# Will this change to a Trainium2 kernel pass its check?

The kernel runs 3 model parts in a row (eva02, sana, gemma270) on the 8 cores of one Trainium2 chip. It is written with Tile and Bass and kept as a source tree under src/, which a build step joins into one file. The check builds it, runs it in the instruction-level simulator with the race detector on, and compares the outputs with a reference. The source before the change passes.

## The change

~~~diff
--- a/src/eva02/attend.py
+++ b/src/eva02/attend.py
@@ -88,11 +88,12 @@
         scores(m, L, s + 1)
         if tile == 1:
             rope.combine(m, L, "q", 1, peaks.next_bank(L), m.act)
-        if tile + 2 < TILES:
-            peaks.half(m, L, tile + 2, 1)
         values(m, L, s)
         if tile + 1 < TILES:
             peaks.move(m, L, tile + 1, SUMS, False, m.act if tile < 6 else m.dve)
+        if tile + 2 < TILES:
+            peaks.half(m, L, tile + 2, 1)
+        if tile + 1 < TILES:
             scores(m, L, s + 2)
         if tile == 6:
             turn_mix(m, L, cols, (0, 1, 2, 3, 4, 5), 4, m.dve)
--- a/src/eva02/norm_in.py
+++ b/src/eva02/norm_in.py
@@ -3,7 +3,7 @@
 from src.eva02 import config as C
 OP = mybir.AluOpType
 ACT = mybir.ActivationFunctionType
-PIECES = 4
+PIECES = 2
 EACH = C.KT // PIECES
 def moments(m, L):
     v, dve = m.nc.vector, m.dve
@@ -28,9 +28,11 @@
             inst = m.nc.tensor.transpose(out[:, j * 128 : (j + 1) * 128], L.z0[:, EACH * c + j : C.D : 8], m.const["eye"])
         done.append(m.pe.mark(inst))
     L.h_at = []
-    for c, lane in zip(range(PIECES), (m.dve, m.act, m.dve, m.act)):
-        lane.wait(strided.strided_at)
-        pieces = [(j * 128, L.mine[:, c, j * 128 : (j + 1) * 128], strided.gain(EACH * c + j), strided.shift(EACH * c + j)) for j in range(EACH)]
-        marks = turn.out_scaled(m, lane, c, pieces, done[c])
-        L.h_at.append(m.exchange.spread(f"h{c}", L.hT[:, c, :, :], L.mine[:, c, :], [marks[-1]], repeat="R p c -> S p R c"))
+    for c in range(PIECES):
+        marks = []
+        for lane, js in ((m.dve, range(0, EACH // 2)), (m.act, range(EACH // 2, EACH))):
+            lane.wait(strided.strided_at)
+            pieces = [(j * 128, L.mine[:, c, j * 128 : (j + 1) * 128], strided.gain(EACH * c + j), strided.shift(EACH * c + j)) for j in js]
+            marks += turn.out_scaled(m, lane, c, pieces, done[c])[-1:]
+        L.h_at.append(m.exchange.spread(f"h{c}", L.hT[:, c, :, :], L.mine[:, c, :], marks, repeat="R p c -> S p R c"))
 
--- a/src/eva02/plan.py
+++ b/src/eva02/plan.py
@@ -4,13 +4,13 @@
 class Plan:
     def __init__(self, m):
         s, place = m.sbuf, m.sbuf.place
-        self.hT = place("e_hT", [128, 4, C.CORES, 256], BF16, "early", 17408)
+        self.hT = place("e_hT", [128, 2, C.CORES, 512], BF16, "early", 17408)
         w = Shelf(s, "e", "work")
         self.cosT = w.put("cosT", [128, C.TOKENS], BF16)
         self.sinT = w.put("sinT", [128, C.TOKENS], BF16)
         self.raw = {"q": w.put("qb", [128, C.TOKENS], BF16), "k": w.put("kb", [128, C.TOKENS], BF16)}
         self.t = w.put("t", [128, 3, 2, 512], BF16)
-        self.mine = w.put("mine", [128, 4, 256], BF16)
+        self.mine = w.put("mine", [128, 2, 512], BF16)
         self.arm = {"q": w.put("qa", [128, C.TOKENS], BF16), "k": w.put("ka", [128, C.TOKENS], BF16)}
         self.peaks = w.put("peaks", [128, C.TOKENS], BF16)
         self.spread = w.put("spread", [128, 8, 128], BF16)
--- a/src/eva02/project.py
+++ b/src/eva02/project.py
@@ -5,6 +5,7 @@
 OP = mybir.AluOpType
 def trade(m, L):
     L.recv_at = m.exchange.spread("mix", L.recv, L.mixT, L.mixT_at, rearrange="R p (S t) -> S p R t")
+    m.stream.hold("e_down0", L.recv_at)
     warm.keep(m, 6, 6, *L.mixT_at)
 def project(m, L, rows):
     marks = []
--- a/src/schedule.py
+++ b/src/schedule.py
@@ -60,7 +60,6 @@
         m.preload("Silu")
         m.stream.issue(upto="e_up2")
         load_cache(m, G, "k", [])
-        m.stream.issue(upto=m.stream.loads[14].name)
         project.trade(m, E)
         scols.turn(3)
         gcols.turn(4)
~~~

## Review

The diff alters hT and mine, the use of turn.out_scaled and the place of peaks.half, adds a new stream.hold on e_down0, and drops one stream.issue. Which lines of src/ name these tiles and calls, and who reads hT and h_at?

~~~text
$ grep -rnE 'hT\b|h_at\b|\.mine\b|out_scaled|\.hold\(|def hold|def issue|stream\.issue|peaks\.half|recv_at|PIECES|e_down0' src
src/sana/mix.py:12:    m.stream.hold("s_up2", L.state_at)
src/sana/norm_in.py:14:        m, L.m1, L.y0, L.z, L.hT, pieces, lambda k: cols.col("sana_g_a", k), lambda k: cols.col("sana_b_a", k), [(0, 8)]
src/sana/project.py:27:    L.h2T_at = turn.normalized(m, L.m2, L.x1, L.z, L.hT, pieces, lambda k: cols.col("sana_g_m", k), lambda k: cols.col("sana_b_m", k))
src/sana/project.py:28:    L.peer_at = m.exchange.to_peer("s_hT", L.hT_peer, L.hT, [L.h2T_at[5], L.h2T_at[8]])
src/sana/plan.py:11:        self.hT = w.put("hT", [128, C.KT, 128], BF16)
src/sana/ffn.py:10:    for g, tokens in enumerate((L.hT, L.hT_peer)):
src/sana/qkv.py:10:    done = dense.group(m, BANKS[n] + c, C.CHUNK, lambda k: L.hT[:, k, :], lambda k: w[:, k, :], range(C.KT), bias, lambda k: L.hT_at[k])
src/sana/qkv.py:41:        done = dense.turned(m, c, lambda k, t: w[:, k, t * 128 : (t + 1) * 128], lambda k: L.hT[:, k, :], range(3), range(C.KT))
src/schedule.py:55:        m.sp.wait(hello, E.h_at[-1])
src/schedule.py:61:        m.stream.issue(upto="e_up2")
src/schedule.py:63:        m.stream.issue(upto=m.stream.loads[14].name)
src/schedule.py:70:        load_cache(m, G, "v", [E.recv_at, *E.early_free])
src/schedule.py:71:        m.stream.issue(upto="s_up0")
src/schedule.py:82:        m.stream.issue()
src/common/turn.py:12:def out_scaled(m, lane, bank, pieces, after):
src/common/turn.py:38:        got = out_scaled(m, lane, bank, [(i * 128, out[:, k, :], scale(k), bias(k)) for i, k in places], turned)
src/common/stream.py:45:    def hold(self, name, *marks):
src/common/stream.py:47:    def issue(self, upto=None):
src/gemma270/qkv.py:13:    L.h_at = m.dve.mark(v.tensor_tensor(L.h, ps[:, :, order.LAST], tables.one_plus(L, 0, 2), OP.mult))
src/gemma270/qkv.py:20:    m.pe.wait(L.h_at)
src/eva02/tokens.py:8:    m.stream.issue(upto="e_qkv")
src/eva02/norm_in.py:6:PIECES = 4
src/eva02/norm_in.py:7:EACH = C.KT // PIECES
src/eva02/norm_in.py:24:    for c in range(PIECES):
src/eva02/norm_in.py:30:    L.h_at = []
src/eva02/norm_in.py:31:    for c, lane in zip(range(PIECES), (m.dve, m.act, m.dve, m.act)):
src/eva02/norm_in.py:33:        pieces = [(j * 128, L.mine[:, c, j * 128 : (j + 1) * 128], strided.gain(EACH * c + j), strided.shift(EACH * c + j)) for j in range(EACH)]
src/eva02/norm_in.py:34:        marks = turn.out_scaled(m, lane, c, pieces, done[c])
src/eva02/norm_in.py:35:        L.h_at.append(m.exchange.spread(f"h{c}", L.hT[:, c, :, :], L.mine[:, c, :], [marks[-1]], repeat="R p c -> S p R c"))
src/eva02/layer.py:11:        m.dve.mark(m.nc.vector.memset(L.zhT[0 : C.OLD, g, C.HID_KT - 1, :], 0.0))
src/eva02/layer.py:41:    L.zh_at, L.zhT_at = {}, {}
src/eva02/layer.py:50:    m.stream.hold("s_o0", part_at)
src/eva02/project.py:7:    L.recv_at = m.exchange.spread("mix", L.recv, L.mixT, L.mixT_at, rearrange="R p (S t) -> S p R t")
src/eva02/project.py:15:        marks.append(dense.group(m, half, 512, lambda k: L.recv[:, k, :], lambda k: views[k // 3][:, k % 3, cols], range(8), bias, lambda k: L.recv_at))
src/eva02/plan.py:7:        self.hT = place("e_hT", [128, 4, C.CORES, 256], BF16, "early", 17408)
src/eva02/plan.py:13:        self.mine = w.put("mine", [128, 4, 256], BF16)
src/eva02/plan.py:41:        self.zhT = f.put("zhT", [128, 2, C.HID_KT, 128], BF16)
src/eva02/ffn.py:43:        marks.append(dense.group(m, base + half, 512, lambda k: L.zhT[:, g, k, :], rhs, range(C.HID_KT), bias, lambda k: L.zhT_at[g][k]))
src/eva02/attend.py:66:    peaks.half(m, L, 1, 0, (4, 5))
src/eva02/attend.py:69:    peaks.half(m, L, 1, 1, (0, 1))
(53 lines in all)
~~~

The list was cut at 40 of 53 lines: it showed the hT writer at src/eva02/norm_in.py:35, turn.out_scaled at src/common/turn.py:12 and hold at src/common/stream.py:45, but no eva02 reader of hT. Which eva02 lines read hT or h_at, and which lines place and wait for peaks.half?

~~~text
$ grep -rnE 'L\.hT\b|L\.h_at|h_at\[|hT\[|\.mine|peaks\.|early_free|def (half|move|next_bank|values|scores|combine)|w\.put|place\(' src/eva02
src/eva02/norm_in.py:30:    L.h_at = []
src/eva02/norm_in.py:33:        pieces = [(j * 128, L.mine[:, c, j * 128 : (j + 1) * 128], strided.gain(EACH * c + j), strided.shift(EACH * c + j)) for j in range(EACH)]
src/eva02/norm_in.py:35:        L.h_at.append(m.exchange.spread(f"h{c}", L.hT[:, c, :, :], L.mine[:, c, :], [marks[-1]], repeat="R p c -> S p R c"))
src/eva02/layer.py:11:        m.dve.mark(m.nc.vector.memset(L.zhT[0 : C.OLD, g, C.HID_KT - 1, :], 0.0))
src/eva02/rope.py:28:def combine(m, L, n, g, bank, lane):
src/eva02/plan.py:7:        self.hT = place("e_hT", [128, 4, C.CORES, 256], BF16, "early", 17408)
src/eva02/plan.py:9:        self.cosT = w.put("cosT", [128, C.TOKENS], BF16)
src/eva02/plan.py:10:        self.sinT = w.put("sinT", [128, C.TOKENS], BF16)
src/eva02/plan.py:11:        self.raw = {"q": w.put("qb", [128, C.TOKENS], BF16), "k": w.put("kb", [128, C.TOKENS], BF16)}
src/eva02/plan.py:12:        self.t = w.put("t", [128, 3, 2, 512], BF16)
src/eva02/plan.py:13:        self.mine = w.put("mine", [128, 4, 256], BF16)
src/eva02/plan.py:14:        self.arm = {"q": w.put("qa", [128, C.TOKENS], BF16), "k": w.put("ka", [128, C.TOKENS], BF16)}
src/eva02/plan.py:15:        self.peaks = w.put("peaks", [128, C.TOKENS], BF16)
src/eva02/plan.py:16:        self.spread = w.put("spread", [128, 8, 128], BF16)
src/eva02/plan.py:17:        self.minus = w.put("minus", [128, 128], BF16)
src/eva02/plan.py:18:        self.va = w.put("va", [128, 8, 2, 66], BF16)
src/eva02/plan.py:19:        self.p = w.put("p", [128, 3, C.TOKENS], BF16)
src/eva02/plan.py:21:        self.peak = w.put("peak", [128, 8, 2, 2], FP32)
src/eva02/plan.py:22:        self.over = w.put("over", [128, 8, 2], FP32)
src/eva02/plan.py:23:        self.mix = w.put("mix", [128, 8, 128], BF16)
src/eva02/plan.py:24:        self.trig = w.put("trig", [128, 2, 8, 32], BF16)
src/eva02/plan.py:25:        self.xstats = w.put("xstats", [128, 2, 6], FP32)
src/eva02/plan.py:26:        self.mv = w.put("mv", [128, 2], FP32)
src/eva02/plan.py:27:        self.std = w.put("std", [128, 1], FP32)
src/eva02/plan.py:28:        self.rstd = w.put("rstd", [128, 1], FP32)
src/eva02/plan.py:30:        self.mixT = place("e_mixT", [128, C.TOKENS], BF16, "work", 38464)
src/eva02/plan.py:31:        self.own = place("e_own", [128, C.D], BF16, "work", 40512)
src/eva02/peaks.py:7:def next_bank(L):
src/eva02/peaks.py:27:def half(m, L, tile, half, banks=None):
src/eva02/peaks.py:38:def move(m, L, tile, bank, fresh, lane):
src/eva02/ffn.py:43:        marks.append(dense.group(m, base + half, 512, lambda k: L.zhT[:, g, k, :], rhs, range(C.HID_KT), bias, lambda k: L.zhT_at[g][k]))
src/eva02/attend.py:7:def scores(m, L, step):
src/eva02/attend.py:17:            q, k = (L.arm[n][peaks.rows(h), :] for n in "qk")
src/eva02/attend.py:21:        row = L.peaks[peaks.rows(h), at].unsqueeze(1).to_broadcast([64, 4, 128])
src/eva02/attend.py:22:        inst = m.nc.tensor.matmul(m.psum.bank(pair + h), L.minus[peaks.rows(h), :], row, start=False, stop=True, skip_group_check=True)
src/eva02/attend.py:28:def values(m, L, step):
src/eva02/attend.py:65:    peaks.whole(m, L, 0, (0, 2))
src/eva02/attend.py:66:    peaks.half(m, L, 1, 0, (4, 5))
src/eva02/attend.py:69:    peaks.half(m, L, 1, 1, (0, 1))
src/eva02/attend.py:70:    peaks.move(m, L, 0, 4, True, m.act)
(55 lines in all)
~~~

The 40 of 55 lines shown gave attend.py's prologue (lines 65 to 70) and the plan.py shelf, but not the hT reader. The diff moves peaks.half behind values and peaks.move; which waits and banks do scores and values of attend.py use around it?

~~~text
$ cat -n src/eva02/attend.py | sed -n '1,80p'
1	from concourse import mybir
2	from src.eva02 import peaks, qkv, rope
3	OP = mybir.AluOpType
4	ACT = mybir.ActivationFunctionType
5	SUMS = 7
6	TILES = 8
7	def scores(m, L, step):
8	    tile, part = divmod(step, 2)
9	    pair = 2 * ((step + 1) % 2)
10	    at = slice(tile * 128, (tile + 1) * 128)
11	    for h in range(2):
12	        m.bank_wait(pair + h)
13	    for j in range(4):
14	        key = (4 * part + j) * 128
15	        for h in range(2):
16	            out = m.psum.bank(pair + h)[:, j * 128 : (j + 1) * 128]
17	            q, k = (L.arm[n][peaks.rows(h), :] for n in "qk")
18	            m.nc.tensor.matmul(out, k[:, key : key + 128], q[:, at], start=j == 0, stop=False, skip_group_check=True)
19	    m.pe.wait(L.row_at[tile])
20	    for h in range(2):
21	        row = L.peaks[peaks.rows(h), at].unsqueeze(1).to_broadcast([64, 4, 128])
22	        inst = m.nc.tensor.matmul(m.psum.bank(pair + h), L.minus[peaks.rows(h), :], row, start=False, stop=True, skip_group_check=True)
23	    m.act.wait(m.pe.mark(inst), L.p_free[step % 3])
24	    src = m.psum.banks(pair, 2).rearrange("p a b -> p (a b)")
25	    mark = m.act.mark(m.nc.scalar.activation(L.p[:, step % 3, :], src, ACT.Exp, bias=m.const["zero"][:, 0:1], scale=0.125))
26	    m.bank_free(mark, pair, pair + 1)
27	    L.p_at[step % 3] = mark
28	def values(m, L, step):
29	    tile, part = divmod(step, 2)
30	    m.pe.wait(L.p_at[step % 3], L.va_at, L.row_at.get(tile + 1) if part else None)
31	    if part == 0:
32	        m.bank_wait(SUMS)
33	    for j in range(4):
34	        for h in range(2):
35	            out = m.psum.bank(SUMS)[:, h * 65 : h * 65 + 65]
36	            at = h * 512 + j * 128
37	            inst = m.nc.tensor.matmul(
38	                out, L.p[:, step % 3, at : at + 128], L.va[:, 4 * part + j, h, 0:65], start=part + j + h == 0, stop=part == 1 and j == 3, skip_group_check=True
39	            )
40	    L.p_free[step % 3] = m.pe.mark(inst)
41	def divide(m, L, tile):
42	    v, dve = m.nc.vector, m.dve
43	    dve.wait(L.p_free[(2 * tile + 1) % 3])
44	    src = m.psum.bank(SUMS, 130).rearrange("p (h e) -> p h e", e=65)
45	    over = L.over[:, tile, :]
46	    dve.wait(dve.mark(v.reciprocal(over, src[:, :, 64])))
47	    out = L.mix[:, tile, :].rearrange("p (h e) -> p h e", h=2)
48	    L.mix_at[tile] = dve.mark(v.tensor_tensor(out, src[:, :, 0:64], over.unsqueeze(2).to_broadcast([128, 2, 64]), OP.mult))
49	    m.bank_free(L.mix_at[tile], SUMS)
50	def turn_mix(m, L, cols, tiles, bank, lane):
51	    m.pe.wait(*(L.mix_at[tile] for tile in tiles))
52	    m.bank_wait(bank)
53	    ps = m.psum.half_words(bank, 128 * len(tiles))
54	    for i, tile in enumerate(tiles):
55	        inst = m.nc.tensor.transpose(ps[:, i * 128 : (i + 1) * 128], L.mix[:, tile, :], m.const["eye"])
56	    lane.wait(m.pe.mark(inst))
57	    dst, bias = L.mixT[:, tiles[0] * 128 : tiles[-1] * 128 + 128], cols.col("eva02_b_v", 0)
58	    if lane is m.act:
59	        inst = m.nc.scalar.activation(dst, ps, ACT.Identity, bias=bias, scale=1.0)
60	    else:
61	        inst = m.nc.vector.tensor_scalar(dst, ps, bias, None, OP.add)
62	    L.mixT_at.append(lane.mark(inst))
63	    m.bank_free(L.mixT_at[-1], bank)
64	def run(m, L, cols):
65	    peaks.whole(m, L, 0, (0, 2))
66	    peaks.half(m, L, 1, 0, (4, 5))
67	    qkv.project(m, L, [("q", 1)], cols)
68	    rope.products(m, L, "q", 1, m.pool, 0)
69	    peaks.half(m, L, 1, 1, (0, 1))
70	    peaks.move(m, L, 0, 4, True, m.act)
71	    scores(m, L, 0)
72	    for tile in (4, 5):
73	        qkv.project_v(m, L, tile)
74	    peaks.join(m, L, 1)
75	    peaks.half(m, L, 2, 0, (5, 4))
76	    for tile in (6, 7):
77	        qkv.project_v(m, L, tile)
78	    L.early_free = [L.v_done]
79	    m.stream.done("e_qkv", L.v_done)
80	    L.mixT_at = []
~~~

The 40 of 55 lines shown also pointed to half at src/eva02/peaks.py:27, move at line 38 and next_bank at line 7. The order of half and move is what the diff alters in attend.py; which banks, marks and waits do they share?

~~~text
$ cat -n src/eva02/peaks.py | sed -n '1,60p'
1	from concourse import mybir
2	OP = mybir.AluOpType
3	X = mybir.AxisListType.X
4	BANKS = (4, 5, 6)
5	def rows(h):
6	    return slice(64 * h, 64 * h + 64)
7	def next_bank(L):
8	    L.bank_turn = getattr(L, "bank_turn", -1) + 1
9	    return BANKS[L.bank_turn % len(BANKS)]
10	def score(m, L, tile, half, banks):
11	    m.pe.wait(L.arm_at["q", tile // 4], L.arm_at["k", half])
12	    for bank in banks:
13	        m.bank_wait(bank)
14	    for h, bank in enumerate(banks):
15	        q, k = (L.arm[n][rows(h), :] for n in "qk")
16	        inst = m.nc.tensor.matmul(m.psum.bank(bank), q[:, tile * 128 : (tile + 1) * 128], k[:, half * 512 : half * 512 + 512], start=True, stop=True)
17	    L.scored[tile, half] = m.pe.mark(inst)
18	def whole(m, L, tile, pairs):
19	    for half in range(2):
20	        score(m, L, tile, half, [pair + half for pair in pairs])
21	    m.dve.wait(L.filled)
22	    for h, pair in enumerate(pairs):
23	        m.dve.wait(L.scored[tile, 1])
24	        src = m.psum.banks(pair, 2).rearrange("p a b -> p (a b)")
25	        L.rounded[tile] = m.dve.mark(m.nc.vector.tensor_reduce(L.spread[:, tile, 64 * h : 64 * h + 1], src, X, OP.max))
26	        m.bank_free(L.rounded[tile], pair, pair + 1)
27	def half(m, L, tile, half, banks=None):
28	    banks = banks or [next_bank(L), next_bank(L)]
29	    score(m, L, tile, half, banks)
30	    for h, bank in enumerate(banks):
31	        m.dve.wait(L.scored[tile, half])
32	        L.peak_at[tile, half] = m.dve.mark(m.nc.vector.tensor_reduce(L.peak[:, tile, h, half : half + 1], m.psum.bank(bank), X, OP.max))
33	        m.bank_free(L.peak_at[tile, half], bank)
34	def join(m, L, tile):
35	    m.dve.wait(L.peak_at[tile, 1], L.filled)
36	    first, second = L.peak[:, tile, :, 0], L.peak[:, tile, :, 1]
37	    L.rounded[tile] = m.dve.mark(m.nc.vector.tensor_tensor(L.spread[:, tile, 0:128:64], first, second, OP.max))
38	def move(m, L, tile, bank, fresh, lane):
39	    m.pe.wait(L.rounded[tile], L.filled)
40	    if fresh:
41	        m.bank_wait(bank)
42	    out = m.psum.bank(bank)[:, 384:512]
43	    lane.wait(m.pe.mark(m.nc.tensor.matmul(out, L.spread[:, tile, :], m.const["eye"], start=fresh, stop=True, skip_group_check=True)))
44	    copy = m.nc.scalar.copy if lane is m.act else m.nc.vector.tensor_copy
45	    L.row_at[tile] = lane.mark(copy(L.peaks[:, tile * 128 : (tile + 1) * 128], out))
46	    if fresh:
47	        m.bank_free(L.row_at[tile], bank)
~~~

attend.py and peaks.py showed that move writes columns 384 to 512 of its bank with start=fresh (True at attend.py:70, False in the diff's call), that half takes a next_bank pair when no banks are given, and that combine at attend.py:90 of the diff also takes next_bank. The loop was not printed: which of these calls follow in lines 80 to 115?

~~~text
$ cat -n src/eva02/attend.py | sed -n '80,125p'
80	    L.mixT_at = []
81	    for tile in range(TILES):
82	        s = 2 * tile
83	        if tile:
84	            if tile + 1 < TILES:
85	                peaks.join(m, L, tile + 1)
86	            if tile + 2 < TILES:
87	                peaks.half(m, L, tile + 2, 0)
88	        scores(m, L, s + 1)
89	        if tile == 1:
90	            rope.combine(m, L, "q", 1, peaks.next_bank(L), m.act)
91	        if tile + 2 < TILES:
92	            peaks.half(m, L, tile + 2, 1)
93	        values(m, L, s)
94	        if tile + 1 < TILES:
95	            peaks.move(m, L, tile + 1, SUMS, False, m.act if tile < 6 else m.dve)
96	            scores(m, L, s + 2)
97	        if tile == 6:
98	            turn_mix(m, L, cols, (0, 1, 2, 3, 4, 5), 4, m.dve)
99	        values(m, L, s + 1)
100	        divide(m, L, tile)
101	    turn_mix(m, L, cols, (6, 7), 5, m.dve)
~~~

Lines 81 to 101 show values, move and half on banks 7, 7 and next_bank pairs, with the next_bank order unchanged. The diff now calls turn.out_scaled twice on bank c with one pair of lanes; do lines 12 to 45 of src/common/turn.py wait for, or free, that bank per call?

~~~text
$ cat -n src/common/turn.py | sed -n '1,45p'
1	from concourse import mybir
2	OP = mybir.AluOpType
3	ACT = mybir.ActivationFunctionType
4	def blocks(m, bank, sources, after=()):
5	    m.pe.wait(m.const["eye_at"], *after)
6	    m.bank_wait(bank)
7	    out = m.psum.half_words(bank)
8	    for i, src in enumerate(sources):
9	        n = src.shape[1]
10	        inst = m.nc.tensor.transpose(out[0:n, i * 128 : i * 128 + src.shape[0]], src, m.const["eye"][0 : src.shape[0], 0 : src.shape[0]])
11	    return m.pe.mark(inst)
12	def out_scaled(m, lane, bank, pieces, after):
13	    lane.wait(after)
14	    marks = []
15	    for at, dst, scale, bias, *rows in pieces:
16	        src = m.psum.half_words(bank)[rows[0] if rows else slice(0, 128), at : at + dst.shape[1]]
17	        if lane is m.act:
18	            inst = m.nc.scalar.activation(dst, src, ACT.Identity, bias=bias, scale=scale)
19	        else:
20	            inst = m.nc.vector.tensor_scalar(dst, src, scale, bias, OP.mult, OP.add)
21	        marks.append(lane.mark(inst))
22	    m.bank_free(marks[-1], bank)
23	    return marks
24	def out_plain(m, lane, dst, src, bank, after):
25	    lane.wait(after)
26	    inst = m.nc.scalar.copy(dst, src) if lane is m.act else m.nc.vector.tensor_copy(dst, src)
27	    mark = lane.mark(inst)
28	    m.bank_free(mark, bank)
29	    return mark
30	def normalized(m, moments, x, z, out, pieces, scale, bias, again=()):
31	    marks, done = {}, []
32	    for ks, _, _ in pieces:
33	        cols = slice(ks[0] * 128, ks[-1] * 128 + 128)
34	        done.append(moments.rows(z[:, cols], x[:, cols]))
35	    for (ks, bank, lane), ready in zip(pieces, done):
36	        turned = blocks(m, bank, [z[:, k * 128 : (k + 1) * 128] for k in ks], [ready])
37	        places = [(i, k) for i, k in enumerate(ks)] + [(ks.index(b), k) for b, k in again if b in ks]
38	        got = out_scaled(m, lane, bank, [(i * 128, out[:, k, :], scale(k), bias(k)) for i, k in places], turned)
39	        marks |= {k: mark for (_, k), mark in zip(places, got)}
40	    return [marks[k] for k in sorted(marks)]
~~~

Line 22 of src/common/turn.py calls m.bank_free once per out_scaled call, so bank c gets a vector mark and then a scalar mark. Where are bank_free and bank_wait defined, where are hold, spread, place and mark, and which lines read E.hT or E.h_at from a name other than L?

~~~text
$ grep -rnE 'def (bank_free|bank_wait|hold|issue|spread|place|mark|wait|half_words|free|done|put)\b|free_at|\.h_at|getattr|hT\[|\.hT,|\.hT\.' src
src/sana/norm_in.py:14:        m, L.m1, L.y0, L.z, L.hT, pieces, lambda k: cols.col("sana_g_a", k), lambda k: cols.col("sana_b_a", k), [(0, 8)]
src/sana/project.py:27:    L.h2T_at = turn.normalized(m, L.m2, L.x1, L.z, L.hT, pieces, lambda k: cols.col("sana_g_m", k), lambda k: cols.col("sana_b_m", k))
src/sana/project.py:28:    L.peer_at = m.exchange.to_peer("s_hT", L.hT_peer, L.hT, [L.h2T_at[5], L.h2T_at[8]])
src/sana/ffn.py:10:    for g, tokens in enumerate((L.hT, L.hT_peer)):
src/sana/qkv.py:10:    done = dense.group(m, BANKS[n] + c, C.CHUNK, lambda k: L.hT[:, k, :], lambda k: w[:, k, :], range(C.KT), bias, lambda k: L.hT_at[k])
src/sana/qkv.py:41:        done = dense.turned(m, c, lambda k, t: w[:, k, t * 128 : (t + 1) * 128], lambda k: L.hT[:, k, :], range(3), range(C.KT))
src/schedule.py:55:        m.sp.wait(hello, E.h_at[-1])
src/common/arena.py:26:    def place(self, name, shape, dtype, region, offset):
src/common/arena.py:35:        aps = [getattr(a, "bass_ap", None) for i in instructions for a in (*i.ins, *i.outs)]
src/common/arena.py:41:    def put(self, name, shape, dtype):
src/common/arena.py:56:    def half_words(self, b, cols=1024):
src/common/stream.py:43:    def done(self, name, mark):
src/common/stream.py:45:    def hold(self, name, *marks):
src/common/stream.py:47:    def issue(self, upto=None):
src/common/machine.py:12:    def mark(self, inst):
src/common/machine.py:19:    def wait(self, *marks):
src/common/machine.py:72:        self.nc.scalar.preload_act_table(getattr(mybir.ActivationFunctionType, function))
src/common/machine.py:73:    def bank_wait(self, bank):
src/common/machine.py:75:    def bank_free(self, mark, *banks):
src/common/consts.py:12:def place(m, shelf):
src/common/exchange.py:28:    def spread(self, name, out, in_, after, **pattern):
src/gemma270/plan.py:63:    L.kv_at = getattr(L, "kv_at", {})
src/gemma270/plan.py:64:    for n, dst in ((which, getattr(L, which)),):
src/gemma270/cache.py:10:    L.keys_at = getattr(L, "keys_at", []) + [turn.out_plain(m, lane, dst, src, bank, done)]
src/gemma270/qkv.py:13:    L.h_at = m.dve.mark(v.tensor_tensor(L.h, ps[:, :, order.LAST], tables.one_plus(L, 0, 2), OP.mult))
src/gemma270/qkv.py:20:    m.pe.wait(L.h_at)
src/build.py:6:module's names by string (globals(), getattr on a module), assignments to another module's names.
src/build.py:52:            if ours and (n not in self.tree.body or getattr(n, "level", 0)):
src/build.py:85:        at = f"{path_of(self.name)}:{getattr(n, 'lineno', 0)}"
src/build.py:116:            outer = [*a.defaults, *filter(None, a.kw_defaults), *getattr(n, "decorator_list", ())]
src/build.py:117:            outer += [x for x in (*(y.annotation for y in args), getattr(n, "returns", None)) if x]
src/build.py:181:    def place(name):
src/eva02/norm_in.py:30:    L.h_at = []
src/eva02/norm_in.py:35:        L.h_at.append(m.exchange.spread(f"h{c}", L.hT[:, c, :, :], L.mine[:, c, :], [marks[-1]], repeat="R p c -> S p R c"))
src/eva02/layer.py:11:        m.dve.mark(m.nc.vector.memset(L.zhT[0 : C.OLD, g, C.HID_KT - 1, :], 0.0))
src/eva02/peaks.py:8:    L.bank_turn = getattr(L, "bank_turn", -1) + 1
src/eva02/ffn.py:34:    L.half_at = getattr(L, "half_at", []) + [m.dve.mark(m.nc.vector.bn_aggr(L.half[:, g, :], L.stats[g].rearrange("p a b -> p (a b)")))]
src/eva02/ffn.py:35:    L.peer_half_at = getattr(L, "peer_half_at", []) + [m.exchange.to_peer(f"half{g}", L.half_peer[1 - g], L.half[:, g, :], [L.half_at[g]])]
src/eva02/ffn.py:43:        marks.append(dense.group(m, base + half, 512, lambda k: L.zhT[:, g, k, :], rhs, range(C.HID_KT), bias, lambda k: L.zhT_at[g][k]))
src/eva02/hidden.py:34:            pieces.append((j * 128, L.zhT[rows, g, k, :], cols.col("eva02_g_hid", k)[rows, :], cols.col("eva02_b_hid", k)[rows, :], rows))
(43 lines in all)
~~~

The grep pointed to bank_wait and bank_free at src/common/machine.py:73 and 75, wait and mark at lines 19 and 12, and hold at src/common/stream.py:45. Since two engines now free one bank, does bank_free keep both marks or replace the first, and how does wait use the count?

~~~text
$ cat -n src/common/machine.py | sed -n '6,80p'
6	        self.e = engine
7	        self.sem = tc.alloc_semaphore(f"{name}_count")
8	        self.n, self.seen, self.section = 0, {}, None
9	    def enter(self, section):
10	        self.n, self.section = 0, section
11	        self.seen = {k: v for k, v in self.seen.items() if k[1] is None}
12	    def mark(self, inst):
13	        inst.then_inc(self.sem, 1)
14	        self.n += 1
15	        return (self.sem, self.n, self.section)
16	    @property
17	    def so_far(self):
18	        return (self.sem, self.n, self.section)
19	    def wait(self, *marks):
20	        for m in marks:
21	            if isinstance(m, list):
22	                self.wait(*m)
23	            elif m is not None and m[2] in (None, self.section):
24	                sem, value, section = m
25	                key = (id(sem), section)
26	                if self.seen.get(key, 0) < value:
27	                    self.e.wait_ge(sem, value)
28	                    self.seen[key] = value
29	class Batch:
30	    def __init__(self, tc, name):
31	        self.sem = tc.alloc_semaphore(name)
32	        self.n = 0
33	    def add(self, lane, out, in_):
34	        lane.e.dma_start(out=out, in_=in_).then_inc(self.sem, 16)
35	        self.n += 16
36	    @property
37	    def all(self):
38	        return (self.sem, self.n, None)
39	class Machine:
40	    def __init__(self, tc, ins):
41	        nc = tc.nc
42	        self.tc, self.nc, self.ins = tc, nc, ins
43	        self.pe = Lane(tc, nc.tensor, "pe")
44	        self.act = Lane(tc, nc.scalar, "act")
45	        self.dve = Lane(tc, nc.vector, "dve")
46	        self.pool = Lane(tc, nc.gpsimd, "pool")
47	        self.sp = Lane(tc, nc.sync, "sp")
48	        self.lanes = (self.pe, self.act, self.dve, self.pool, self.sp)
49	        self.sbuf = arena.Sbuf(nc)
50	        self.psum = arena.Psum(nc)
51	        self.const = {}
52	        self.stream = None
53	        self.exchange = None
54	    @contextmanager
55	    def section(self, name):
56	        done = {}
57	        for lane in self.lanes:
58	            lane.enter(name)
59	        self.psum.free = [None] * 8
60	        before = {i.name for i in self.nc.all_instructions()}
61	        with self.tc.tile_critical(name=name, done=done):
62	            self.also, self.named = {}, []
63	            yield self
64	            body = [i for i in self.nc.all_instructions() if i.name not in before]
65	            mine = [*self.sbuf.touched(body), self.psum.t[:], *self.named]
66	            for lane in self.lanes[:4]:
67	                if lane.n:
68	                    done[(lane.sem, lane.n)] = mine
69	            for (sem, value, _), tensors in self.also.items():
70	                done[(sem, value)] = tensors
71	    def preload(self, function):
72	        self.nc.scalar.preload_act_table(getattr(mybir.ActivationFunctionType, function))
73	    def bank_wait(self, bank):
74	        self.pe.wait(self.psum.free[bank])
75	    def bank_free(self, mark, *banks):
76	        for b in banks:
77	            self.psum.free[b] = mark
~~~

bank_free at machine.py:75-77 replaces the old mark, so in the changed norm_in.py the scalar mark on bank c drops the vector mark. attend.py:2 imports qkv, whose project fills raw q and k: which banks does qkv.py write next, after which marks, and how does it index hT?

~~~text
$ cat -n src/eva02/qkv.py | sed -n '1,60p'
1	from concourse import mybir
2	from src.eva02 import norm_in
3	from src.eva02.norm_in import EACH
4	ACT = mybir.ActivationFunctionType
5	BANKS = {("k", 0): 4, ("k", 1): 5, ("q", 0): 6, ("q", 1): 6}
6	def project(m, L, parts, cols):
7	    for n, g in parts:
8	        m.bank_wait(BANKS[n, g])
9	    marks = {}
10	    for c in range(norm_in.PIECES):
11	        m.pe.wait(L.h_at[c])
12	        for n, g in parts:
13	            m.pe.wait(L.w_at[n])
14	            for j in range(EACH):
15	                k = EACH * c + j
16	                tokens = L.hT[:, c, 4 * g : 4 * g + 4, j * 128 : (j + 1) * 128]
17	                marks[n, g] = m.nc.tensor.matmul(m.psum.bank(BANKS[n, g]), L.w[n][:, k, :], tokens, start=k == 0, stop=k == 7)
18	            if c == norm_in.PIECES - 1:
19	                marks[n, g] = m.pe.mark(marks[n, g])
20	    for n, g in parts:
21	        m.act.wait(marks[n, g], cols.ready)
22	        dst, bank = L.raw[n][:, g * 512 : (g + 1) * 512], BANKS[n, g]
23	        L.raw_at[n, g] = m.act.mark(m.nc.scalar.activation(dst, m.psum.bank(bank), ACT.Identity, bias=cols.col(f"eva02_b_{n}", 0), scale=1.0))
24	        m.bank_free(L.raw_at[n, g], bank)
25	def project_v(m, L, tile):
26	    bank = 7 - tile // 4
27	    if tile % 4 == 0:
28	        m.bank_wait(bank)
29	    m.pe.wait(L.w_at["v"])
30	    out = m.psum.bank(bank)[:, (tile % 4) * 128 : (tile % 4 + 1) * 128]
31	    for k in range(8):
32	        c, j = divmod(k, EACH)
33	        inst = m.nc.tensor.matmul(out, L.hT[:, c, tile, j * 128 : (j + 1) * 128], L.w["v"][:, k, :], start=k == 0, stop=k == 7)
34	    L.v_done = m.pe.mark(inst)
35	    if tile % 4 == 3:
36	        keep_v(m, L, tile // 4, bank)
37	def keep_v(m, L, g, bank):
38	    m.act.wait(L.v_done, L.va_ones)
39	    src = m.psum.bank(bank).rearrange("p (t h e) -> p t h e", t=4, h=2)
40	    for h in range(2):
41	        L.va_at = m.act.mark(m.nc.scalar.copy(L.va[:, g * 4 : g * 4 + 4, h, 0:64], src[:, :, h, :]))
42	    m.bank_free(L.va_at, bank)
~~~

qkv.py indexes hT by EACH and PIECES (lines 10-16, 32) and waits L.h_at[c] before banks 4, 5 and 6. Open are the users of banks 0 and 1 after norm_in and the dropped issue at schedule.py:63. What does src/schedule.py order around norm_in, trade, the issue calls and sections?

~~~text
$ cat -n src/schedule.py | sed -n '22,88p'
22	    nc.sync.dma_start(out=target[a:b, 1:8], in_=source[a:b, 1:8], cond=pid == 0)
23	def program(tc, ins, outs):
24	    nc = tc.nc
25	    y0_all = nc.dram_tensor("y0_all", [1024, 1024], outs[0].dtype)[:, :]
26	    y1_all = nc.dram_tensor("y1_all", [1024, 1152], outs[0].dtype)[:, :]
27	    m = Machine(tc, ins)
28	    m.stream, m.exchange = Stream(m), Exchange(m)
29	    m.pid = nc.sync.partition_id()
30	    m.stream.plan(eva_loads(ins) + sana_loads(ins) + gemma_loads(ins))
31	    E = EvaPlan(m)
32	    S = SanaPlan(m, E.y)
33	    G = GemmaPlan(m, S.y)
34	    shelf = Shelf(m.sbuf, "c", "const")
35	    consts.place(m, shelf)
36	    cols = consts.Columns(m, shelf, "e", EVA_COLS)
37	    scols = consts.Columns(m, shelf, "s", SANA_COLS)
38	    gcols = consts.Columns(m, shelf, "g", gemma_cols())
39	    rows = consts.Rows(m, shelf, 2496)
40	    strided = consts.Strided(m, shelf, "eva02_g_a", "eva02_b_a")
41	    with m.section("eva02"):
42	        consts.load(m, m.act)
43	        tokens.load_own(m, E)
44	        consts.build(m)
45	        hello = m.exchange.hello(m.const["ones_at"])
46	        for x in (cols, scols, gcols, rows):
47	            x.clear()
48	        strided.load(m.act)
49	        tokens.load_trig(m, E)
50	        cols.load(m.act)
51	        eva02.begin(m, E)
52	        eva02.fill(m, E)
53	        strided.widen()
54	        eva02.projections(m, E, cols, strided)
55	        m.sp.wait(hello, E.h_at[-1])
56	        rows.load(m.sp, ROWS)
57	        scols.load(m.sp)
58	        gcols.load(m.sp)
59	        attend.run(m, E, cols)
60	        m.preload("Silu")
61	        m.stream.issue(upto="e_up2")
62	        load_cache(m, G, "k", [])
63	        m.stream.issue(upto=m.stream.loads[14].name)
64	        project.trade(m, E)
65	        scols.turn(3)
66	        gcols.turn(4)
67	        turn_keys = lambda groups, banks, lane=m.act: [cache.turn_keys(m, G, n, bank, lane) for n, bank in zip(groups, banks)]
68	        beside_norm = lambda i: turn_keys(*(((0, 1, 2), (4, 5, 6)), ((3, 4, 5), (2, 3, 7)))[i])
69	        eva02.rest(m, E, cols, rows, lambda half, mark: norm_in.moments(m, S, half, mark), beside_norm)
70	        load_cache(m, G, "v", [E.recv_at, *E.early_free])
71	        m.stream.issue(upto="s_up0")
72	    with m.section("sana"):
73	        m.preload("Gelu_apprx_tanh")
74	        there = []
75	        def beside_norm():
76	            there.append(m.exchange.to_first("y0", y0_all, E.y, E.y_at))
77	            turn_keys((6, 7), (6, 0))
78	        def beside_state():
79	            turn_keys((8, 9), (4, 5), m.dve)
80	            gemma_tables.build(m, G, gcols)
81	        sana.to_norm(m, S, scols, rows, beside_norm, beside_state)
82	        m.stream.issue()
83	    with tc.manual_schedule(engines={mybir.EngineType.SP}):
84	        last_sections(m, E, S, G, scols, rows, outs, there, y0_all, y1_all)
85	def last_sections(m, E, S, G, scols, rows, outs, there, y0_all, y1_all):
86	    nc, wait = m.nc, m.exchange
87	    with m.section("y0_there"):
88	        wait.await_at_first(there[0], y0_all)
~~~

schedule.py:63 issued up to loads[14] before trade; lines 64 to 71 now leave the loads after e_up2 until after eva02.rest, unless rest issues. Banks 0 and 1 stay open inside projections at line 54. How do done, hold and issue of src/common/stream.py order loads and waits, and on which engine?

~~~text
$ cat -n src/common/stream.py | sed -n '1,80p'
1	from src.common import arena
2	from src.common.arena import BF16
3	def ktiles(w, a, b, rows=None):
4	    lo, hi = rows or (0, w.shape[0])
5	    return w[lo:hi, a:b].rearrange("(k p) n -> p k n", p=128)
6	class Load:
7	    def __init__(self, name, parts):
8	        self.name, self.parts = name, parts
9	        self.ready = self.freed = self.slot = None
10	        self.after = ()
11	class Stream:
12	    def __init__(self, m):
13	        self.m = m
14	        ring = m.sbuf.place("ring", [128, arena.SLOTS, arena.SLOT_BYTES // 2], BF16, "ring", 0)
15	        self.slots = [ring[:, i, :] for i in range(arena.SLOTS)]
16	        self.sems = [m.tc.alloc_semaphore(f"slot{i}") for i in range(arena.SLOTS)]
17	        self.level = [0] * arena.SLOTS
18	        self.loads, self.issued, self.by_name = [], 0, {}
19	    def plan(self, loads):
20	        for load in loads:
21	            i = len(self.loads)
22	            load.slot = i % arena.SLOTS
23	            self.level[load.slot] += 16 * len(load.parts)
24	            load.ready = (self.sems[load.slot], self.level[load.slot], None)
25	            self.loads.append(load)
26	            self.by_name[load.name] = load
27	    def view(self, load, part):
28	        at, shape, _ = load.parts[part]
29	        n = 1
30	        for d in shape[1:]:
31	            n *= d
32	        flat = self.slots[load.slot][0 : shape[0], at : at + n]
33	        return flat if len(shape) == 2 else flat.rearrange("p (a b) -> p a b", b=shape[2])
34	    def use(self, name, part=0):
35	        load = self.by_name[name]
36	        self.m.pe.wait(load.ready)
37	        return self.view(load, part)
38	    def use_all(self, name, n):
39	        load = self.by_name[name]
40	        self.m.pe.wait(load.ready)
41	        tiles = sum(shape[1] for _, shape, _ in load.parts)
42	        return self.slots[load.slot][:, 0 : tiles * n].rearrange("p (k n) -> p k n", n=n)
43	    def done(self, name, mark):
44	        self.by_name[name].freed = mark
45	    def hold(self, name, *marks):
46	        self.by_name[name].after = marks
47	    def issue(self, upto=None):
48	        lane = self.m.sp
49	        while self.issued < len(self.loads):
50	            i = self.issued
51	            load = self.loads[i]
52	            if i >= arena.SLOTS:
53	                lane.wait(self.loads[i - arena.SLOTS].freed)
54	            lane.wait(*load.after)
55	            for part, (_, _, source) in enumerate(load.parts):
56	                lane.e.dma_start(out=self.view(load, part), in_=source).then_inc(self.sems[load.slot], 16)
57	            self.issued += 1
58	            if load.name == upto:
59	                return
~~~

Stream.issue (lines 47 to 59) waits on SP for the slot's freed mark and load.after, then starts each DMA on SP. Dropping line 63 could block if SP work of eva02.rest needs a load issued only at line 71. What does layer.py order in projections (banks 0, 1) and in rest before part_at at line 50?

~~~text
$ cat -n src/eva02/layer.py | sed -n '1,70p'
1	from src.common import pair, warm
2	from src.eva02 import config as C
3	from src.eva02 import ffn, hidden, norm_in, project, qkv, rope
4	def fill(m, L):
5	    g, pool = m.nc.gpsimd, m.pool
6	    pool.mark(g.memset(L.minus, -1.0))
7	    L.filled = pool.mark(g.memset(L.spread, 0.0))
8	    L.va_ones = pool.mark(g.memset(L.va, 1.0))
9	def clear_old(m, L):
10	    for g in range(2):
11	        m.dve.mark(m.nc.vector.memset(L.zhT[0 : C.OLD, g, C.HID_KT - 1, :], 0.0))
12	def begin(m, L):
13	    for name in ("scored", "rounded", "raw_at", "products_at", "turn_free", "arm_at", "row_at", "peak_at", "mix_at"):
14	        setattr(L, name, {})
15	    L.bank_turn = -1
16	    L.p_at, L.p_free = [None] * 3, [None] * 3
17	def projections(m, L, cols, strided):
18	    warm.keep(m, 7, 7, m.const["hot_at"])
19	    norm_in.moments(m, L)
20	    norm_in.send(m, L, strided)
21	    rope.tables(m, L)
22	    m.preload("Exp")
23	    cols.turn(0)
24	    warm.keep(m, 7, 8)
25	    parts = ("k", 0), ("k", 1), ("q", 0)
26	    qkv.project(m, L, parts, cols)
27	    for slot, (n, g) in enumerate(parts):
28	        rope.products(m, L, n, g, m.dve, slot)
29	    for tile in (0, 1):
30	        qkv.project_v(m, L, tile)
31	    for (n, g), lane in zip(parts, (m.act, m.dve, m.act)):
32	        rope.combine(m, L, n, g, qkv.BANKS[n, g], lane)
33	    for tile in (2, 3):
34	        qkv.project_v(m, L, tile)
35	def rest(m, L, cols, rows, with_half, meanwhile):
36	    clear_old(m, L)
37	    marks = project.project(m, L, rows)
38	    project.residual(m, L, marks, lambda: meanwhile(0))
39	    project.turn_own(m, L, cols)
40	    ffn.gate_up(m, L, rows)
41	    L.zh_at, L.zhT_at = {}, {}
42	    hidden.normalize(m, L, 1)
43	    meanwhile(1)
44	    warm.keep(m, 3, 3, L.half_at[1])
45	    hidden.turned(m, L, 1, cols, (4, 5, 6), (m.act, m.dve, m.act))
46	    hidden.normalize(m, L, 0)
47	    own_turned = lambda half: half == 0 and hidden.turned(m, L, 0, cols, (7, 4, 5), (m.act, m.dve, m.act))
48	    marks = ffn.down(m, L, rows, 1, 0, own_turned)
49	    part_at = pair.send_sums(m, "part", L.part_peer, L.part, C.SPANS, marks, 0)
50	    m.stream.hold("s_o0", part_at)
51	    marks = ffn.down(m, L, rows, 0, 2)
52	    L.y_at = pair.finish(m, L.x1, L.part_peer, part_at, L.y, C.SPANS, marks, 2, with_half)
~~~

layer.py:20-26 shows cols.turn(0) between norm_in.send and qkv.project, so likely bank 0 is rewritten before L.h_at is waited; line 49 leaves the SP question open. The bodies of cols.turn, rope.tables, exchange.spread and pair.send_sums were not printed. Does the check report two unordered accesses to bank 0, or a stop?

## Verdict

1. norm_in.py now fills banks 0 and 1 with four pieces each; DVE reads the first two and ACT the last two. Four pieces of 128 half words fit in the 1024 of half_words (arena.py:56).
2. Before, one lane read each bank, and turn.py:22 freed it with that lane's last mark. Now out_scaled runs twice per bank, and machine.py:75-77 replaces the DVE mark with the ACT mark. bank_wait (73-74) then waits for ACT alone.
3. The spread takes both marks, so qkv.py:11 is likely ordered through L.h_at. But layer.py:23 calls cols.turn(0) before qkv.project; likely it transposes into bank 0 after waiting for ACT alone, while DVE may still read columns 0 to 255. rope.tables at line 21 could add an order; its body was not read, so this stays open. This risk weighs most.
4. hT and mine keep their bytes; qkv.py:10-16 and 32-33 index by PIECES and EACH.
5. peaks.half after move keeps the next_bank order; values and move use bank 7, scores banks 0 to 3, half banks 4 to 6 (attend.py:81-100, peaks.py:4-9). No cycle was found.
6. The dropped issue delays loads until schedule.py:71, after rest. If send_sums (layer.py:49) waits on SP for marks of ffn.down, this could deadlock. Its engine was not read; open, weighed second.

Forecast: data race.

## The check

~~~text
tile_stack_eva02_sana_gemma270.py: 43 modules, 1848 lines
E   concourse.bass_interp.WorkerRaceCondition: Worker process crashed during simulation: 1 (exit code 1), 2 (exit code 1), 3 (exit code 1), 4 (exit code 1), 5 (exit code 1), 6 (exit code 1), 7 (exit code 1), 8 (exit code 1)
E   Worker 1 raised bass_rust.PsumBankConflict: PSUM bank conflict (core 0): Activation READ(banks) and the earlier DVE READ(banks) both use PSUM bank 0, partitions 0-31, and nothing orders them: the earlier instruction is DVE instruction #11 and engine Activation is only synchronized with DVE instructions through #10. Two engines may not access one 2048-byte PSUM bank within the same 32-partition quadrant at the same time, reads included and whether or not their bytes overlap (here partitions 0-127 on DVE and 0-127 on Activation): the bank is one single-ported RAM per partition and the hardware does not arbitrate. On trn2 the NEFF runs to completion and NRT reports TRAINIUM_NC_ERROR_TYPE_PSUM_COLLISION (NRT_EXEC_COMPLETED_WITH_ERR, code 1004), a colliding read can return corrupted data and a colliding Activation or DVE write is mostly dropped; measured for every pairing of a PE write, an Activation read or write and a DVE read or write in one block, clean across quadrants and across banks. Order the two with a semaphore wait, or put them on different banks. (neuron-cc's scheduler fe
E   Prior Instruction I-294 : DVE TensorScalarPtr wait:S[pe_count]>=2 out=[dt.bfloat16@timed_kernel/e_mine_103_set:[[1024, 128], [1, 128]]] in=[dt.bfloat16@banks_set:[[8192, 128], [1, 128]], dt.float32@timed_kernel/c_strided_214_set:[[16, 128], [1, 1]], dt.float32@timed_kernel/c_strided_214_set+8:[[16, 128], [1, 1]]] op0=AluOpType.mult reverse0=False op1=AluOpType.add reverse1=False apply_transpose=False is_tensor_scalar_addr=False is_scalar_tensor_tensor=False is_tensor_tensor_scan=False negate_second_output=False  update:S[dve_count]++1 layer=timed_kernel
E   Current Instruction I-298 : ACT Activation wait:S[pe_count]>=2 out=[dt.bfloat16@timed_kernel/e_mine_103_set+256:[[1024, 128], [1, 128]]] in=[dt.bfloat16@banks_set+256:[[8192, 128], [1, 128]], dt.float32@timed_kernel/c_strided_214_set+10:[[16, 128], [1, 1]], dt.float32@timed_kernel/c_strided_214_set+2:[[16, 128], [1, 1]], 0] func=ActivationFunctionType.Identity  update:S[act_count]++1 layer=timed_kernel
E   Prior READ AP: PhysicalAccessPattern(ap=[[8192, 128], [1, 128]], offset=0, dtype=dt.bfloat16, dynamic_ap_info=None, memref='banks', memsetref='banks_set', shape_register=None, bass_ap=None)
E   Current READ AP: PhysicalAccessPattern(ap=[[8192, 128], [1, 128]], offset=256, dtype=dt.bfloat16, dynamic_ap_info=None, memref='banks', memsetref='banks_set', shape_register=None, bass_ap=None)
E   Prior Instruction Traceback:
E     File "test_sim_stack_eva02_sana_gemma270.py", line 1161, in test_tile_stack_eva02_sana_gemma270
E       _rtest()
E     File "test_sim_stack_eva02_sana_gemma270.py", line 867, in test_tile_stack_eva02_sana_gemma270
E       _ret = tile_stack_eva02_sana_gemma270_kernel(tc, ins, outs)
E     File "src/main.py:12, in tile_stack_eva02_sana_gemma270_kernel
E       schedule__program(tc, ins, outs)
E     File "src/schedule.py:54, in schedule__program
E       eva02_layer__projections(m, E, cols, strided)
E     File "src/eva02/layer.py:20, in eva02_layer__projections
E       eva02_norm_in__send(m, L, strided)
E     File "src/eva02/norm_in.py:36, in eva02_norm_in__send
E       marks += common_turn__out_scaled(m, lane, c, pieces, done[c])[-1:]
E     File "src/common/turn.py:20, in common_turn__out_scaled
E       inst = m.nc.vector.tensor_scalar(dst, src, scale, bias, common_turn__OP.mult, common_turn__OP.add)
E   Current Instruction Traceback:
E     File "test_sim_stack_eva02_sana_gemma270.py", line 1161, in test_tile_stack_eva02_sana_gemma270
E       _rtest()
E     File "test_sim_stack_eva02_sana_gemma270.py", line 867, in test_tile_stack_eva02_sana_gemma270
E       _ret = tile_stack_eva02_sana_gemma270_kernel(tc, ins, outs)
E     File "src/main.py:12, in tile_stack_eva02_sana_gemma270_kernel
E       schedule__program(tc, ins, outs)
E     File "src/schedule.py:54, in schedule__program
E       eva02_layer__projections(m, E, cols, strided)
E     File "src/eva02/layer.py:20, in eva02_layer__projections
E       eva02_norm_in__send(m, L, strided)
E     File "src/eva02/norm_in.py:36, in eva02_norm_in__send
E       marks += common_turn__out_scaled(m, lane, c, pieces, done[c])[-1:]
E     File "src/common/turn.py:18, in common_turn__out_scaled
E       inst = m.nc.scalar.activation(dst, src, common_turn__ACT.Identity, bias=bias, scale=scale)
E   (The other workers' errors are in this exception's `raised`, and on stderr.)
1 failed
~~~

## Finding the cause

The output answered: DVE instruction 11 and the ACT activation both read PSUM bank 0 with nothing ordering them, at turn.py:20 and turn.py:18, called from norm_in.py:36. The trace named this pair, not a later PE rewrite. How do the transposes of the changed norm_in.py fill the banks, and could each lane get its own?

~~~text
$ cat -n src/eva02/norm_in.py | sed -n '1,40p'
1	from concourse import mybir
2	from src.common import turn
3	from src.eva02 import config as C
4	OP = mybir.AluOpType
5	ACT = mybir.ActivationFunctionType
6	PIECES = 2
7	EACH = C.KT // PIECES
8	def moments(m, L):
9	    v, dve = m.nc.vector, m.dve
10	    dve.wait(L.own_at)
11	    for h in range(2):
12	        last = dve.mark(v.bn_stats(L.xstats[:, h, :], L.own[:, h * 512 : (h + 1) * 512]))
13	    dve.wait(last)
14	    joined = dve.mark(v.bn_aggr(L.mv, L.xstats.rearrange("p a b -> p (a b)")))
15	    m.act.wait(joined, m.const["ones_at"])
16	    root = m.act.mark(m.nc.scalar.activation(L.std, L.mv[:, 1:2], ACT.Sqrt, bias=m.const["eps"], scale=1.0))
17	    dve.wait(root)
18	    over = dve.mark(v.reciprocal(L.rstd, L.std))
19	    dve.wait(over)
20	    L.z_at = dve.mark(v.tensor_scalar(L.z0, L.own, L.mv[:, 0:1], L.rstd, OP.subtract, OP.mult))
21	def send(m, L, strided):
22	    m.pe.wait(L.z_at, m.const["eye_at"])
23	    done = []
24	    for c in range(PIECES):
25	        m.bank_wait(c)
26	        out = m.psum.half_words(c, EACH * 128)
27	        for j in range(EACH):
28	            inst = m.nc.tensor.transpose(out[:, j * 128 : (j + 1) * 128], L.z0[:, EACH * c + j : C.D : 8], m.const["eye"])
29	        done.append(m.pe.mark(inst))
30	    L.h_at = []
31	    for c in range(PIECES):
32	        marks = []
33	        for lane, js in ((m.dve, range(0, EACH // 2)), (m.act, range(EACH // 2, EACH))):
34	            lane.wait(strided.strided_at)
35	            pieces = [(j * 128, L.mine[:, c, j * 128 : (j + 1) * 128], strided.gain(EACH * c + j), strided.shift(EACH * c + j)) for j in js]
36	            marks += turn.out_scaled(m, lane, c, pieces, done[c])[-1:]
37	        L.h_at.append(m.exchange.spread(f"h{c}", L.hT[:, c, :, :], L.mine[:, c, :], marks, repeat="R p c -> S p R c"))
~~~

Lines 24 to 36 put all four transposes of c in bank c with one mark done[c], and both lanes read it; the old PIECES = 4 used banks 0 to 3. Does exchange.spread in src/common/exchange.py accept two marks, and on which engine does it wait?

~~~text
$ cat -n src/common/exchange.py | sed -n '1,75p'
1	from concourse.replica_groups import get_cc_xor_peer_info, get_hbm_peer
2	from src.common.arena import FP32, WIDTH
3	ARMS, CORES = 128, 8
4	ENGINES = 8
5	def route_to_first(logical):
6	    peer = get_cc_xor_peer_info(logical, logical % CORES)
7	    mask, kept = peer.peer_dma_mask, 0
8	    for bit in range(16):
9	        if mask >> bit & 1 and kept.bit_count() < ENGINES:
10	            kept |= 1 << bit
11	    assert kept.bit_count() == ENGINES
12	    return peer.peer_pid, peer.peer_routing_id, kept
13	class Exchange:
14	    PAIR_ENGINES = 16
15	    def __init__(self, m):
16	        self.m = m
17	        self.at = 0
18	        self.sent = {}
19	    def box(self, name, shape, dtype):
20	        n = WIDTH[dtype]
21	        for d in shape[1:]:
22	            n *= d
23	        t = self.m.sbuf.place(name, shape, dtype, "mail", self.at)
24	        self.at += -(-n // 32) * 32
25	        return t
26	    def semaphores(self, name):
27	        return self.m.tc.alloc_semaphore(f"{name}_there"), self.m.tc.alloc_semaphore(f"{name}_here")
28	    def spread(self, name, out, in_, after, **pattern):
29	        m = self.m
30	        there, here = self.semaphores(name)
31	        m.pool.wait(*after)
32	        m.nc.gpsimd.remote_dma_broadcast_einops(out, in_, remote_sem=there, local_sem=here, **pattern)
33	        self.sent[name] = (here, m.nc.gpsimd.remote_dma_broadcast_local_sem_inc, None)
34	        return (there, 16, None)
35	    def hello(self, after):
36	        out = self.box("hello", [128, 8, 2], FP32)
37	        return self.spread("hello", out, self.m.const["zero"][:, 0:2], [after], repeat="R p c -> S p R c")
38	    def to_peer(self, name, out, in_, after):
39	        m, g = self.m, self.m.nc.gpsimd
40	        there, here = self.semaphores(name)
41	        m.pool.wait(*after)
42	        for arm in g.switch_core_id(n=ARMS):
43	            peer = get_hbm_peer(arm.pa)
44	            assert peer.peer_dma_mask.bit_count() == self.PAIR_ENGINES
45	            g.remote_dma(out, in_, there, here, peer.peer_pid, peer.peer_routing_id, peer.peer_dma_mask)
46	        self.sent[name] = (here, self.PAIR_ENGINES, None)
47	        return (there, self.PAIR_ENGINES, None)
48	    def to_first(self, name, whole, in_, after):
49	        m, g = self.m, self.m.nc.gpsimd
50	        there, here = self.semaphores(name)
51	        m.pool.wait(*after)
52	        for arm in g.switch_core_id(n=ARMS):
53	            rank = arm.logical % CORES
54	            if rank:
55	                g.remote_dma(whole[rank * 128 : (rank + 1) * 128, :], in_, there, here, *route_to_first(arm.logical))
56	            else:
57	                g.sem_inc(here, ENGINES)
58	        self.sent[name] = (here, ENGINES, None)
59	        m.named.append(whole)
60	        return there
61	    def await_at_first(self, there, whole):
62	        m, s = self.m, self.m.nc.sync
63	        total = (CORES - 1) * ENGINES
64	        s.wait_ge(there, (m.pid == 0) * total)
65	        s.clobber_nop([s.lower_ap(whole)])
66	        m.also[m.sp.mark(s.nop())] = [whole]
67	    def pass_after(self, mark, whole):
68	        m, s = self.m, self.m.nc.sync
69	        m.sp.wait(mark)
70	        s.keepalive_nop([s.lower_ap(whole)])
71	        m.also[m.sp.mark(s.nop())] = [whole]
72	    def settle(self, *arrivals):
73	        self.m.pool.wait(*self.sent.values(), *arrivals)
~~~

exchange.py lines 28 to 34 answer: spread waits for every mark in after on the pool lane, so both marks are accepted; send_sums was not read, but to_peer also waits on pool. The patch gives each lane its own bank, 2 * c + half. Does the check still report two readers of one bank?

The message is a PSUM bank conflict: an ACT activation (turn.py:18) and DVE instruction 11 (turn.py:20) both read bank 0, and ACT is synchronized with DVE only through instruction 10. In norm_in.py, PIECES = 2 makes lines 24 to 29 put four transposes in bank c, with one mark done[c]. Lines 33 to 36 then hand columns 0 to 255 to DVE and 256 to 511 to ACT, from that bank. Both wait for the same pe_count of at least 2 and neither waits for the other, so they may read the single-ported bank together although their bytes do not overlap. Before, each bank had one reading lane. The new inner loop over (m.dve, m.act) at line 33, with bank c at line 36, set it off.

~~~diff
--- a/src/eva02/norm_in.py
+++ b/src/eva02/norm_in.py
@@ -21,18 +21,20 @@
 def send(m, L, strided):
     m.pe.wait(L.z_at, m.const["eye_at"])
     done = []
-    for c in range(PIECES):
-        m.bank_wait(c)
-        out = m.psum.half_words(c, EACH * 128)
-        for j in range(EACH):
-            inst = m.nc.tensor.transpose(out[:, j * 128 : (j + 1) * 128], L.z0[:, EACH * c + j : C.D : 8], m.const["eye"])
+    n = EACH // 2
+    for bank in range(2 * PIECES):
+        m.bank_wait(bank)
+        out = m.psum.half_words(bank, n * 128)
+        for j in range(n):
+            inst = m.nc.tensor.transpose(out[:, j * 128 : (j + 1) * 128], L.z0[:, n * bank + j : C.D : 8], m.const["eye"])
         done.append(m.pe.mark(inst))
     L.h_at = []
     for c in range(PIECES):
         marks = []
-        for lane, js in ((m.dve, range(0, EACH // 2)), (m.act, range(EACH // 2, EACH))):
+        for half, lane in enumerate((m.dve, m.act)):
             lane.wait(strided.strided_at)
-            pieces = [(j * 128, L.mine[:, c, j * 128 : (j + 1) * 128], strided.gain(EACH * c + j), strided.shift(EACH * c + j)) for j in js]
-            marks += turn.out_scaled(m, lane, c, pieces, done[c])[-1:]
+            bank, at = 2 * c + half, half * n * 128
+            pieces = [(j * 128, L.mine[:, c, at + j * 128 : at + (j + 1) * 128], strided.gain(n * bank + j), strided.shift(n * bank + j)) for j in range(n)]
+            marks += turn.out_scaled(m, lane, bank, pieces, done[bank])[-1:]
         L.h_at.append(m.exchange.spread(f"h{c}", L.hT[:, c, :, :], L.mine[:, c, :], marks, repeat="R p c -> S p R c"))
 
~~~

The bank conflict is likely gone: DVE reads banks 0 and 2, ACT reads banks 1 and 3, each freed by its own lane. The kernel likely passes, with two spreads h0 and h1 kept; the later loads after schedule.py:71 remain the least certain part.

~~~text
tile_stack_eva02_sana_gemma270.py: 43 modules, 1850 lines
Relative error of output 0 in the simulator: 4.699e-03
Relative error of output 1 in the simulator: 4.261e-03
Relative error of output 2 in the simulator: 5.581e-03
1 passed
~~~

The fix was run again with one part left out at a time (lines of the changed kernel):
- src/eva02/norm_in.py:24: needed; without it: E   NameError: name 'n' is not defined
- src/eva02/norm_in.py:33: needed; without it: E   NameError: name 'half' is not defined
- src/eva02/norm_in.py:35: needed; without it: E   NameError: name 'js' is not defined

## Why

In send of src/eva02/norm_in.py the change put four transposes into bank c and let DVE read two of them and ACT the other two. On bank 0 both reads waited for pe_count of at least 2, but ACT was synchronized with DVE only through instruction 10, not 11. The check stopped with a PsumBankConflict between turn.py:20 and turn.py:18. With one bank per lane, 2 * c + half, and the rest of the change in place, the run passed. The leave-one-out runs ended in NameErrors and isolate nothing further.

Step 3 gave most weight to a later PE rewrite of bank 0; the reported pair was two reads of different columns, and no run tested the rewrite alone.

In send, two lanes reading one bank with nothing ordering the reads failed, while one reading lane per bank held.

Read before the verdict: src/eva02/attend.py:1-80, src/eva02/peaks.py:1-60, src/eva02/attend.py:80-125, src/common/turn.py:1-45, src/common/machine.py:6-80, src/eva02/qkv.py:1-60, src/schedule.py:22-88, src/common/stream.py:1-80, src/eva02/layer.py:1-70.
